# Will this change to a Trainium2 kernel pass its check?

The kernel runs 3 model parts in a row (qformer, siglip, santa) on the 8 cores of one Trainium2 chip. It is written with Tile and Bass and kept as a source tree under src/, which a build step joins into one file. The check builds it, runs it in the instruction-level simulator with the race detector on, and compares the outputs with a reference. The source before the change passes.

## The change

~~~diff
--- a/src/common/exchange.py
+++ b/src/common/exchange.py
@@ -21,27 +21,30 @@
             route = self.route(arm.logical, arm.logical ^ 1)
             for dst, src in sends:
                 self.cc.remote_dma(dst, src, remote_sem=self.slots[name], **route)
-            total = len(sends) * bin(route["dma_engine_mask"]).count("1")
+            total = len(sends) * engines(route)
         self.cc.wait_inc(self.slots[name], total, acquire=list(self.posts[name]))
     def to_half(self, name, sends):
-        slot = self.slots[name]
+        slot, sent = self.slots[name], self.slots[name + " sent"]
         for arm in self.kit.tc.SwitchCoreId([mybir.EngineType.Pool], n=NODE):
             rank = arm.logical % CORES
-            for other in range(rank % 2, CORES, 2):
+            done = total = 0
+            for other in sorted(range(rank % 2, CORES, 2), key=lambda o: o // 4 == rank // 4):
+                route = self.route(arm.logical, arm.logical - rank + other)
                 for dst, src in sends(rank // 2):
-                    self.cc.remote_dma(dst, src, remote_sem=slot, **self.route(arm.logical, arm.logical - rank + other))
-            arrivals = [(len(sends(o // 2)), self.route(o, rank)["dma_engine_mask"]) for o in range(rank % 2, CORES, 2)]
-            total = sum(n * bin(mask).count("1") for n, mask in arrivals)
+                    self.cc.remote_dma(dst, src, remote_sem=slot, local_sem=sent, **route)
+                    done += engines(route)
+                total += len(sends(other // 2)) * engines(self.route(arm.logical - rank + other, arm.logical))
+            sources = [src for _, src in sends(rank // 2)]
+            self.cc.wait_inc(sent, done, acquire_for_writing=sources, block_collective=True)
             self.cc.wait_inc(slot, total, acquire=list(self.posts[name]))
     def to_first(self, name, sends):
         slot = self.slots[name]
-        masks = {rank: self.route(rank, 0)["dma_engine_mask"] for rank in range(CORES)}
         for arm in self.kit.tc.SwitchCoreId([mybir.EngineType.Pool], n=NODE):
             rank = arm.logical % CORES
             for dst, src in sends(rank):
                 self.cc.remote_dma(dst, src, remote_sem=slot, **self.route(arm.logical, arm.logical - rank))
             if rank == 0:
-                total = sum(len(sends(r)) * bin(masks[r]).count("1") for r in range(CORES))
+                total = sum(len(sends(r)) * engines(self.route(r, 0)) for r in range(CORES))
                 self.cc.wait_inc(slot, total, acquire=list(self.posts[name]))
     @staticmethod
     def route(here, there):
@@ -51,6 +54,8 @@
         return {"pid": address.pnc, "routing_id": address.rid, "dma_engine_mask": mask}
     def close(self):
         self.context.__exit__(None, None, None)
+def engines(route):
+    return bin(route["dma_engine_mask"]).count("1")
 def gather(dst, src, pattern, **sizes):
     return "repeat", dst, src, pattern, sizes
 def scatter(dst, src, pattern, **sizes):
--- a/src/qformer/plan.py
+++ b/src/qformer/plan.py
@@ -87,6 +87,7 @@
             "values": [self.cv[:, 4:8, :]],
             "mix1": [self.all1_a[:, :, :], self.all1_b[:, :, :]],
             "mix2": [self.mixT2[:, :, :]],
+            "mix2 sent": [],
             "parts": [self.parts[:, :]],
             "xn0": [self.all_xn0[:, :, :]],
         }
--- a/src/schedule.py
+++ b/src/schedule.py
@@ -43,8 +43,8 @@
         wires = Exchange(kit, two.posts(one))
         qformer.rows_out(kit, one, wires)
         siglip.attend(kit, two, wires, stream, one.all_xn0)
+        siglip.feed_forward(kit, two, wires, stream, one.all_y0)
         qformer.output(kit, one)
-        siglip.feed_forward(kit, two, wires, stream, one.all_y0)
         siglip.hand_over(kit, two, wires, three)
         wires.close()
         wires = Exchange(kit, three.posts(two))
~~~

## Review

The change rewrites to_half in src/common/exchange.py with a new "sent" semaphore, adds a "mix2 sent" slot in src/qformer/plan.py, and moves siglip.feed_forward ahead of qformer.output in src/schedule.py. How does src/common/exchange.py allocate slots, semaphores and posts, and how do to_half and the other sends wait at present?

~~~text
$ cat -n src/common/exchange.py | sed -n '1,75p'
1	from concourse import mybir
2	from concourse.libnrt import PhysicalAddress, get_dma_mask_from_physical, logical_to_physical_core_id
3	from src.common.mesh import CORES
4	GROUP = [list(range(CORES))]
5	NODE = 128
6	class Exchange:
7	    def __init__(self, kit, posts):
8	        self.kit, self.posts = kit, posts
9	        shared = [ap for aps in posts.values() for ap in aps]
10	        self.context = kit.tc.collective(replica_groups=GROUP, shared_outs=shared, sems=len(posts))
11	        self.cc = self.context.__enter__()
12	        self.slots = dict(zip(posts, self.cc.sems, strict=True))
13	    def post(self, name, sends):
14	        total = 0
15	        for kind, dst, src, pattern, sizes in sends:
16	            form = {kind: pattern, "sizes": sizes}
17	            total += self.cc.remote_dma_broadcast_einops(dst, src, remote_sem=self.slots[name], **form)
18	        self.cc.wait_inc(self.slots[name], total, acquire=list(self.posts[name]))
19	    def swap(self, name, sends):
20	        for arm in self.kit.tc.SwitchCoreId([mybir.EngineType.Pool], n=NODE):
21	            route = self.route(arm.logical, arm.logical ^ 1)
22	            for dst, src in sends:
23	                self.cc.remote_dma(dst, src, remote_sem=self.slots[name], **route)
24	            total = len(sends) * bin(route["dma_engine_mask"]).count("1")
25	        self.cc.wait_inc(self.slots[name], total, acquire=list(self.posts[name]))
26	    def to_half(self, name, sends):
27	        slot = self.slots[name]
28	        for arm in self.kit.tc.SwitchCoreId([mybir.EngineType.Pool], n=NODE):
29	            rank = arm.logical % CORES
30	            for other in range(rank % 2, CORES, 2):
31	                for dst, src in sends(rank // 2):
32	                    self.cc.remote_dma(dst, src, remote_sem=slot, **self.route(arm.logical, arm.logical - rank + other))
33	            arrivals = [(len(sends(o // 2)), self.route(o, rank)["dma_engine_mask"]) for o in range(rank % 2, CORES, 2)]
34	            total = sum(n * bin(mask).count("1") for n, mask in arrivals)
35	            self.cc.wait_inc(slot, total, acquire=list(self.posts[name]))
36	    def to_first(self, name, sends):
37	        slot = self.slots[name]
38	        masks = {rank: self.route(rank, 0)["dma_engine_mask"] for rank in range(CORES)}
39	        for arm in self.kit.tc.SwitchCoreId([mybir.EngineType.Pool], n=NODE):
40	            rank = arm.logical % CORES
41	            for dst, src in sends(rank):
42	                self.cc.remote_dma(dst, src, remote_sem=slot, **self.route(arm.logical, arm.logical - rank))
43	            if rank == 0:
44	                total = sum(len(sends(r)) * bin(masks[r]).count("1") for r in range(CORES))
45	                self.cc.wait_inc(slot, total, acquire=list(self.posts[name]))
46	    @staticmethod
47	    def route(here, there):
48	        source, target = logical_to_physical_core_id(here), logical_to_physical_core_id(there)
49	        address = PhysicalAddress.from_phys(target)
50	        mask = get_dma_mask_from_physical(source, target)
51	        return {"pid": address.pnc, "routing_id": address.rid, "dma_engine_mask": mask}
52	    def close(self):
53	        self.context.__exit__(None, None, None)
54	def gather(dst, src, pattern, **sizes):
55	    return "repeat", dst, src, pattern, sizes
56	def scatter(dst, src, pattern, **sizes):
57	    return "rearrange", dst, src, pattern, sizes
~~~

The change moves one line in src/schedule.py, so the stage order around it matters. Which stages run before and after siglip.feed_forward and qformer.output?

~~~text
$ cat -n src/schedule.py | sed -n '1,75p'
1	from concourse import mybir
2	from concourse.bass import ds
3	from src.common.arena import Arena
4	from src.common.consts import Consts
5	from src.common.exchange import Exchange
6	from src.common.kit import Kit
7	from src.common.order import section
8	from src.common.stream import Stream, small
9	from src.qformer import layer as qformer
10	from src.qformer.loads import early_vectors, middle_vectors
11	from src.qformer.loads import late_vectors as qformer_vectors
12	from src.qformer.loads import source as qformer_source
13	from src.qformer.plan import Plan as QformerPlan
14	from src.santa import layer as santa
15	from src.santa.loads import late_vectors as santa_vectors
16	from src.santa.loads import source as santa_source
17	from src.santa.plan import Plan as SantaPlan
18	from src.santa.plan import constants as santa_constants
19	from src.siglip import layer as siglip
20	from src.siglip.loads import late_vectors as siglip_vectors
21	from src.siglip.loads import source as siglip_source
22	from src.siglip.plan import Plan as SiglipPlan
23	def run(tc, ins, outs):
24	    with tc.nc.sbuf_tensor("slab", [128, Arena.total()], mybir.dt.uint8):
25	        kit = Kit(tc, ins, outs, tc.nc.sbuf_base - Arena.total())
26	        kit.consts = Consts(kit)
27	        one = QformerPlan(kit)
28	        two = SiglipPlan(kit, one.end)
29	        three = SantaPlan(kit, two.end, two.pack)
30	        loads = [*qformer_source(kit, one), *siglip_source(kit, two), *santa_source(kit, three)]
31	        vectors = [*qformer_vectors(kit, one, two.pack), *siglip_vectors(kit, two), *santa_vectors(kit, three)]
32	        stream = Stream(kit, between(loads, vectors, "w_co", "w_v of siglip"))
33	        wires = Exchange(kit, one.posts())
34	        start(kit, one, two, three)
35	        stream.batch("w_o")
36	        qformer.self_attention(kit, one, wires)
37	        qformer.source_keys(kit, one, wires)
38	        qformer.first_close(kit, one, wires, stream)
39	        qformer.cross_attention(kit, one, wires)
40	        qformer.feed_forward(kit, one, wires, stream, two.pack)
41	        qformer.hand_over(kit, one, wires, stream)
42	        wires.close()
43	        wires = Exchange(kit, two.posts(one))
44	        qformer.rows_out(kit, one, wires)
45	        siglip.attend(kit, two, wires, stream, one.all_xn0)
46	        qformer.output(kit, one)
47	        siglip.feed_forward(kit, two, wires, stream, one.all_y0)
48	        siglip.hand_over(kit, two, wires, three)
49	        wires.close()
50	        wires = Exchange(kit, three.posts(two))
51	        siglip.rows_out(kit, two, wires)
52	        santa.columns(kit, three, wires, two.all_xn3)
53	        gate = santa.attend(kit, three, wires)
54	        stream.batch("w_o of santa", gate)
55	        siglip.output(kit, two)
56	        santa.finish(kit, three, wires, two.x2_cols)
57	        wires.close()
58	        santa.output(kit, three)
59	def between(loads, vectors, first, last):
60	    names = [name for name, _, _ in loads]
61	    places = range(names.index(first), names.index(last))
62	    size, out = -(-len(vectors) // len(places)), []
63	    for k, load in enumerate(loads):
64	        out.append(load)
65	        if k in places:
66	            at = (k - places[0]) * size
67	            out.append(("vec2", None, vectors[at : at + size]))
68	    return out
69	def start(kit, one, two, three):
70	    with section(kit, "start") as s:
71	        read = s.op("dve", (), kit.dve.memset, three.own32[:, ds(kit.half["dve"], 1)], 0.0)
72	        first, rest = early_vectors(kit, one)
73	        small(s, "vec0", "act", first)
74	        small(s, "vec1", "act", [*rest, *middle_vectors(kit, one)])
75	        kit.consts.build(s)
~~~

The file shows that Exchange zips posts with cc.sems and that shared outs are flattened from the posts; the change gives to_half a second slot, name + " sent". The schedule shows qformer.output stands before siglip.feed_forward. Where is to_half called, and with which names?

~~~text
$ grep -rnE 'to_half|to_first|wires\.(swap|post)|mix2|all_y0' src
src/schedule.py:47:        siglip.feed_forward(kit, two, wires, stream, one.all_y0)
src/common/exchange.py:26:    def to_half(self, name, sends):
src/common/exchange.py:36:    def to_first(self, name, sends):
src/qformer/cross.py:58:    out_a = add_col(s, "dve", plan.mix2_a[:, :], a[:, 0:128], plan.b_cv[:, 0:1], [marks[1]])
src/qformer/cross.py:59:    return out_a, add_col(s, "act", plan.mix2_b[:, :], b[LOW, 0:128], plan.b_cv[LOW, 1:2], [marks[2]])
src/qformer/layer.py:38:    wires.post("mix1", [gather(plan.all1_a[:, :, :], plan.mix1_a[:, :], ROWS), gather(plan.all1_b[:, :, :], plan.mix1_b[:, :], ROWS)])
src/qformer/layer.py:48:    wires.swap("keys", source.key_swap(plan))
src/qformer/layer.py:76:    wires.swap("values", source.value_swap(plan))
src/qformer/layer.py:77:def to_half(plan):
src/qformer/layer.py:79:    return lambda g: [(plan.mixT2[:, g, :], plan.mix2_a[:, :]), (plan.mixT2[third(g), 4 + g // 2, :], plan.mix2_b[:, :])]
src/qformer/layer.py:98:        s.keep([mixed[0]], plan.mix2_a)
src/qformer/layer.py:99:        s.keep([mixed[1]], plan.mix2_b)
src/qformer/layer.py:107:    wires.to_half("mix2", to_half(plan))
src/qformer/layer.py:138:    wires.post("parts", [scatter(plan.parts[:, :], plan.part[:, :], "R (S r) n -> S (R r) n")])
src/qformer/layer.py:153:    wires.post("xn0", [gather(plan.all_xn0[:, :, :], plan.xn0[:, :], "R (t r) n -> S (R r) t n", t=2)])
src/qformer/layer.py:155:    wires.post("y0", [gather(plan.all_y0[:, :, :], plan.y0[:, :], "R (t r) n -> S (R r) t n", t=2)])
src/qformer/layer.py:158:    kit.sp.dma_start(rows, plan.all_y0[:, :, :])
src/qformer/plan.py:71:                "mix2_a": bf(128, c.HALF),
src/qformer/plan.py:72:                "mix2_b": bf(64, c.HALF),
src/qformer/plan.py:79:                "all_y0": bf(128, 2, c.DIM),
src/qformer/plan.py:89:            "mix2": [self.mixT2[:, :, :]],
src/santa/layer.py:20:    wires.post("qkv", [scatter(plan.received[:, :, :], plan.sent[:, :], "R (S b) n -> S b R n")])
src/santa/layer.py:35:    wires.post("mix", [gather(plan.all_mix[:, :, :], plan.mix[:, :], ROWS)])
src/santa/layer.py:45:    wires.to_first("y2", lambda rank: [(plan.all_y2[:, rank, :], plan.y2[:, :])])
src/siglip/layer.py:27:    wires.post("mix3", [scatter(plan.all_a[:, :, :], plan.mix_a[:, :, :], "R p S n -> S p R n"), thin])
src/siglip/layer.py:28:def feed_forward(kit, plan, wires, stream, all_y0):
src/siglip/layer.py:31:        picked = close.pick(s, plan, all_y0)
src/siglip/layer.py:52:        s.rest(all_y0, plan.x, plan.x1, plan.xn, plan.hmT, plan.hid, plan.all_a, plan.all_b, plan.w_o, plan.w_up, plan.w_down)
src/siglip/layer.py:56:    wires.post("parts3", [scatter(plan.parts[:, :], plan.part[:, :], "R (S r) n -> S (R r) n")])
src/siglip/layer.py:72:    wires.post("xn3", [gather(plan.all_xn3[:, :], plan.xn3[:, :], "R r n -> S (R r) n")])
src/siglip/layer.py:73:    wires.post("cols3", [scatter(plan.x2_cols[:, :], plan.y1_wide[:, :], "R r (S n) -> S (R r) n")])
src/siglip/layer.py:75:    wires.post("y1", [gather(plan.all_y1[:, :, :, :], plan.y1[:, :], "R (t r) n -> S t R r n", t=2)])
src/siglip/close.py:6:def pick(s, plan, all_y0):
src/siglip/close.py:7:    return copy(s, "dve", plan.x[:, :], all_y0[:, ds(s.kit.half["dve"], 1), :].squeeze(1))
src/siglip/plan.py:44:            "y0": [before.all_y0[:, :, :]],
~~~

The schedule builds QformerPlan first and hands one.end to SiglipPlan. Where does src/qformer/plan.py place mixT2 and the tensors that to_half sends?

~~~text
$ cat -n src/qformer/plan.py | sed -n '1,80p'
1	from src.common.arena import BF16, F32
2	from src.common.norm import Stats
3	from src.common.softmax import Soft
4	from src.qformer import config as c
5	class Plan:
6	    def __init__(self, kit):
7	        bf = lambda *shape: (list(shape), BF16)
8	        lay = kit.line_up
9	        for name, tensor in lay(
10	            "act",
11	            {
12	                "xs": bf(128, 2, c.DIM),
13	                "x": bf(128, c.DIM),
14	                "xqT": bf(128, c.TILES, c.HALF),
15	                "w_q": bf(128, c.TILES, c.COLS),
16	                "w_k": bf(128, c.TILES, c.COLS),
17	                "w_v": bf(128, c.TILES, c.COLS),
18	                "xsT": bf(128, c.TILES, c.POSITIONS),
19	                "q_a": bf(128, c.HALF),
20	                "q_b": bf(64, c.HALF),
21	                "k_a": bf(128, c.POSITIONS),
22	                "k_b": bf(64, c.POSITIONS),
23	                "v": bf(128, 2, c.COLS),
24	                "p": bf(128, c.HEADS, c.POSITIONS),
25	                "pT": bf(128, c.HEADS * 2, c.HALF),
26	            },
27	        ).items():
28	            setattr(self, name, tensor)
29	        wide = {"cp": bf(128, c.HEADS, c.SOURCE), "cpT": bf(128, c.HEADS * 8, c.HALF)}
30	        self.cp, self.cpT = lay("act", wide, at=3 * c.DIM * 2).values()
31	        self.mem = kit.place("mem", "a0", 0, [128, 4, c.SOURCE_DIM])
32	        self.memT = kit.place("memT", "a1", 0, [128, c.SOURCE_TILES, c.OWN])
33	        self.w_ck, self.w_cv, self.w_o, self.w_co = lay(
34	            "a2",
35	            {
36	                "w_ck": bf(128, c.SOURCE_TILES, c.COLS),
37	                "w_cv": bf(128, c.SOURCE_TILES, c.COLS),
38	                "w_o": bf(128, c.TILES, c.DIM),
39	                "w_co": bf(128, c.TILES, c.DIM),
40	            },
41	        ).values()
42	        self.w_up, self.w_down = lay("a3", {"w_up": bf(128, c.TILES, c.HIDDEN), "w_down": bf(128, c.TILES, c.DIM)}).values()
43	        self.ck_a, self.ck_b, self.cv = lay(
44	            "kv", {"ck_a": bf(128, 2, c.OWN), "ck_b": bf(64, 2, c.OWN), "cv": bf(128, 8, c.COLS)}
45	        ).values()
46	        self.w_cq, self.mixT, self.xn, self.x1T, self.x2T, self.hid, self.cq_a, self.cq_b = lay(
47	            "row",
48	            {
49	                "w_cq": bf(128, c.TILES, c.COLS),
50	                "mixT": bf(128, c.TILES, c.HALF),
51	                "xn": bf(128, c.DIM),
52	                "x1T": bf(128, c.TILES, c.HALF),
53	                "x2T": bf(128, c.TILES, c.HALF),
54	                "hid": bf(128, c.TILES, c.HALF),
55	                "cq_a": bf(128, c.HALF),
56	                "cq_b": bf(64, c.HALF),
57	            },
58	        ).values()
59	        (self.rows,) = lay("act", {"rows0": ([32, c.DIM], F32)}, at=12288).values()
60	        self.wire(kit)
61	        self.vectors(kit)
62	    def wire(self, kit):
63	        bf = lambda *shape: (list(shape), BF16)
64	        placed = kit.line_up(
65	            "wire",
66	            {
67	                "mix1_a": bf(128, c.HALF),
68	                "mix1_b": bf(64, c.HALF),
69	                "all1_a": bf(128, 8, c.HALF),
70	                "all1_b": bf(64, 8, c.HALF),
71	                "mix2_a": bf(128, c.HALF),
72	                "mix2_b": bf(64, c.HALF),
73	                "mixT2": bf(128, c.TILES, c.HALF),
74	                "part": bf(128, c.DIM),
75	                "parts": bf(128, c.DIM),
76	                "xn0": bf(32, c.DIM),
77	                "all_xn0": bf(128, 2, c.DIM),
78	                "y0": bf(32, c.DIM),
79	                "all_y0": bf(128, 2, c.DIM),
80	            },
~~~

The moved line is siglip.feed_forward in src/schedule.py, which now runs ahead of qformer.output and takes one.all_y0. What does src/siglip/layer.py read, write and release in feed_forward and attend?

~~~text
$ cat -n src/siglip/layer.py | sed -n '1,80p'
1	from src.common.exchange import gather, scatter
2	from src.common.matmul import preload, warm
3	from src.common.order import section
4	from src.santa import attention as keys_ahead
5	from src.santa import config as after
6	from src.siglip import attention, close, fold, mlp
7	from src.siglip import config as c
8	def attend(kit, plan, wires, stream, received):
9	    with section(kit, "siglip_attention") as s:
10	        warm(s, 14, 0)
11	        arrived = attention.arrive(s, plan, received)
12	        gate = s.gate(arrived[0])
13	        q_out, k_out, v_done, scored = attention.project(s, plan, arrived)
14	        turned, exps, mixed = attention.attend(s, plan, scored, v_done)
15	        preload(s, kit.ACT.Gelu_apprx_tanh)
16	        evacuated, copied = attention.send_copies(s, plan, mixed)
17	        s.keep(copied, plan.mix_a, plan.mix_b)
18	        for n, bank in enumerate((1, 2, 5, 6)):
19	            s.banks([turned[n]], bank)
20	        s.banks([evacuated[0]], 4)
21	        s.banks([evacuated[1]], 3)
22	        s.banks([exps[3]], 7, 0)
23	        s.rest(received, plan.hT, plan.w_q, plan.w_k, plan.w_v, plan.q, plan.k, plan.v, plan.p, plan.pT)
24	        s.rest(plan.pack.cols, *plan.soft.tensors, kit.consts.eye, kit.consts.zeros, kit.consts.spill)
25	    stream.batch("w_o of siglip", gate)
26	    thin = scatter(plan.all_b[:, :], plan.mix_b[:, :, :], "R i S n -> S (R i) n")
27	    wires.post("mix3", [scatter(plan.all_a[:, :, :], plan.mix_a[:, :, :], "R p S n -> S p R n"), thin])
28	def feed_forward(kit, plan, wires, stream, all_y0):
29	    with section(kit, "siglip_feed_forward") as s:
30	        rows = (5, 6, 7)
31	        picked = close.pick(s, plan, all_y0)
32	        close.residual(s, plan, rows, picked)
33	        sums, banks = (3, 4, 2), (6, 7, 0, 1, 5)
34	        mlp.start(s, plan, sums)
35	        warm(s, 10, 0)
36	        projected = close.project(s, plan, rows)
37	        gate = s.gate(projected[0])
38	        kept, normed = close.norm(s, plan, rows, (0, 1, 7), projected, lambda: warm(s, 14, 1))
39	        hid = [mlp.up(s, plan, 0, banks[0], each=normed), mlp.up(s, plan, 1, banks[1])]
40	        mlp.residual(s, plan, sums, kept)
41	        for m in range(2, c.HIDDEN_TILES):
42	            hid.append(mlp.up(s, plan, m, banks[m % 5], [hid[m - 5]] if m >= 5 else ()))
43	            mlp.down(s, plan, m - 2, sums, hid[m - 2])
44	        for m in (c.HIDDEN_TILES - 2, c.HIDDEN_TILES - 1):
45	            summed = mlp.down(s, plan, m, sums, hid[m])
46	        preload(s, kit.ACT.Exp)
47	        out = mlp.finish(s, plan, sums, summed)
48	        s.keep(out, plan.part)
49	        for mark, bank in zip(out, sums):
50	            s.banks([mark], bank)
51	        s.banks([hid[-1]], *banks)
52	        s.rest(all_y0, plan.x, plan.x1, plan.xn, plan.hmT, plan.hid, plan.all_a, plan.all_b, plan.w_o, plan.w_up, plan.w_down)
53	        s.rest(plan.b_o, plan.b_down, plan.pack.cols, *plan.stats.tensors)
54	        s.rest(*kit.consts.close, *kit.consts.quarter, kit.consts.zeros, kit.consts.spill)
55	    stream.batch("w_qkv of santa", gate)
56	    wires.post("parts3", [scatter(plan.parts[:, :], plan.part[:, :], "R (S r) n -> S (R r) n")])
57	def hand_over(kit, plan, wires, next_plan):
58	    with section(kit, "siglip_fold") as s:
59	        keys = keys_ahead.past_keys(s, next_plan, (0, 1), (6, 7), "act")
60	        rows = fold.rows(s, plan, (3, 4, 2))
61	        warm(s, 16, 0)
62	        done = fold.hand_over(s, plan, after.EPS, rows)
63	        wide = fold.widen(s, plan, rows)
64	        s.keep([done], plan.xn3)
65	        s.keep(rows, plan.y1)
66	        s.keep([wide], plan.y1_wide)
67	        s.banks(rows, 3, 4, 2)
68	        s.banks([done], 0)
69	        s.banks(keys, 6, 7)
70	        s.rest(plan.parts, plan.y1, next_plan.k, next_plan.kT, *plan.stats.tensors[:4])
71	        s.rest(kit.consts.fold, kit.consts.eye, kit.consts.power, kit.consts.zeros)
72	    wires.post("xn3", [gather(plan.all_xn3[:, :], plan.xn3[:, :], "R r n -> S (R r) n")])
73	    wires.post("cols3", [scatter(plan.x2_cols[:, :], plan.y1_wide[:, :], "R r (S n) -> S (R r) n")])
74	def rows_out(kit, plan, wires):
75	    wires.post("y1", [gather(plan.all_y1[:, :, :, :], plan.y1[:, :], "R (t r) n -> S t R r n", t=2)])
76	def output(kit, plan):
77	    kit.sp.dma_start(kit.outs[1][:, :], plan.all_y1[:, :, :, :].rearrange("t R r n -> (t R r) n"))
~~~

The plan for SigLIP lists "y0": [before.all_y0] at line 44 and the Q-Former plan lists mix2 at line 89. How is the SigLIP plan placed in the slab, and what lies over all_y0, mix2_a and mix2_b?

~~~text
$ cat -n src/siglip/plan.py | sed -n '1,70p'
1	from src.common.arena import BF16, F32
2	from src.common.norm import Stats
3	from src.common.softmax import Soft
4	from src.common.vectors import Pack
5	from src.siglip import config as c
6	class Plan:
7	    def __init__(self, kit, vec_at):
8	        bf = lambda *shape: (list(shape), BF16)
9	        lay = kit.line_up
10	        for name, tensor in {
11	            **lay("a4", {f"w_{n}": bf(128, c.TILES, c.COLS) for n in "qkv"}),
12	            **lay("a2", {"s_w_o": bf(128, c.TILES, c.DIM)}),
13	            **lay("a1", {"s_w_up": bf(128, c.TILES, c.HIDDEN)}),
14	            **lay("a0", {"s_w_down": bf(128, c.HIDDEN_TILES, c.DIM)}),
15	            **lay(
16	                "act",
17	                {
18	                    "hT": bf(128, c.TILES, c.POSITIONS),
19	                    "s_q": bf(c.HEAD, c.HEADS, c.POSITIONS),
20	                    "s_k": bf(c.HEAD, c.HEADS, c.POSITIONS),
21	                    "s_v": bf(128, 2, 3 * c.HEAD),
22	                    "s_p": bf(128, 4, c.POSITIONS),
23	                    "s_pT": bf(128, c.HEADS, 2, c.POSITIONS),
24	                },
25	            ),
26	            **lay("kv", {"s_xn": bf(128, c.DIM), "hmT": bf(128, c.TILES, c.HALF), "s_hid": bf(128, c.HIDDEN_TILES, c.HALF)}),
27	            **lay("row", {"x": bf(128, c.ONCE), "x1": bf(128, c.DIM)}),
28	            **lay("wire", {"s_mix_a": bf(128, 8, c.HALF), "s_mix_b": bf(c.THIN, 8, c.HALF), "s_all_a": bf(128, 8, c.HALF),
29	                           "s_all_b": bf(128, c.HALF), "s_part": bf(128, c.DIM), "s_parts": bf(128, c.DIM)}, at=20352),
30	            **lay("wire", {"xn3": bf(16, c.DIM), "all_xn3": bf(128, c.DIM), "x2_cols": bf(128, 256),
31	                           "y1_wide": bf(16, 2048), "y1": bf(32, c.DIM)}),
32	        }.items():
33	            setattr(self, name.removeprefix("s_"), tensor)
34	        self.all_y1 = kit.nc.dram_tensor("all_y1", [2, 8, 16, c.DIM], BF16)
35	        self.pack = Pack(kit, "pack", vec_at, c.PACKED)
36	        at = vec_at + Pack.size(sum(c.PACKED.values()))
37	        self.b_o, self.b_down = lay("vec", {"s_b_o": bf(1, c.DIM), "s_b_down": bf(1, c.DIM)}, at).values()
38	        at += 2 * 2 * c.DIM
39	        self.soft = Soft(kit, "ss", "vec", at, 128, 4)
40	        self.stats = Stats(kit, "sn", "vec", at + Soft.size(4), 128, 6)
41	        self.end = at + Soft.size(4) + Stats.size(6)
42	    def posts(self, before):
43	        return {
44	            "y0": [before.all_y0[:, :, :]],
45	            "mix3": [self.all_a[:, :, :], self.all_b[:, :]],
46	            "parts3": [self.parts[:, :]],
47	            "xn3": [self.all_xn3[:, :]],
48	            "cols3": [self.x2_cols[:, :]],
49	        }
~~~

The to_half rewrite waits with acquire_for_writing and block_collective on a local semaphore. The remote_dma and wait_inc used by Exchange come from kit.tc.collective. Where does the Tile Python source define wait_inc and the collective's own argument rules?

~~~text
$ grep -rnE 'def wait_inc|class TileCollective|TileCollectiveCtx|block_collective' lib/concourse/tile.py
(library or docs, not printed)
~~~

The SigLIP plan places y1_wide in the "wire" group like mix2_a, so reuse matters later. The grep pointed to lib/concourse/tile.py lines 603 to 806. What does a wait_inc with block_collective=True execute, hold and require?

~~~text
$ cat -n lib/concourse/tile.py | sed -n '603,682p'
(library or docs, not printed)
~~~

The same grep pointed to wait_inc at lib/concourse/tile.py line 727 and to its return at line 806. What does the method do with acquire, acquire_for_writing and a slot?

~~~text
$ cat -n lib/concourse/tile.py | sed -n '683,762p'
(library or docs, not printed)
~~~

The library text showed that a wait with block_collective=True executes on Pool, and that a point-to-point send with local_sem adds one for each engine that its masks name. The hazards named are the rewriting of mix2_a and mix2_b after the sends, and the order of the all_y0 copy against stream batches and overwrites. How does src/common/stream.py queue its batches?

~~~text
$ cat -n src/common/stream.py | sed -n '1,70p'
1	from src.common.order import RING, section
2	class Stream:
3	    def __init__(self, kit, loads):
4	        self.kit, self.todo, self.turn = kit, list(loads), 0
5	    def batch(self, until, gate=None):
6	        kit = self.kit
7	        with section(kit, "stream") as s:
8	            if gate is not None:
9	                kit.sp.wait_ge(kit.lines.gate, gate)
10	            name, vectors = None, {}
11	            while name != until:
12	                name, tensor, parts = self.todo.pop(0)
13	                if name.startswith("vec"):
14	                    vectors.setdefault(name, []).extend(t for t, _, _ in parts)
15	                    for _, dst, src in parts:
16	                        s.mark(name, kit.sp.dma_start(dst, src), 16)
17	                    continue
18	                marks = []
19	                for dst, src in parts:
20	                    line = f"load{self.turn % RING}"
21	                    self.turn += 1
22	                    if s.count.get(line):
23	                        s.wait("sp", (line, s.count[line]))
24	                    marks.append(s.mark(line, kit.sp.dma_start(dst, src), 16))
25	                s.keep(marks, tensor)
26	            for line, tensors in vectors.items():
27	                s.keep([(line, s.count[line])], *unique(tensors))
28	def unique(tensors):
29	    return {id(tensor): tensor for tensor in tensors}.values()
30	def small(s, line, queue, loads):
31	    for _, dst, src in loads:
32	        mark = s.mark(line, s.engines[queue].dma_start(dst, src), 16)
33	    s.keep([mark], *unique(tensor for tensor, _, _ in loads))
34	def by_rows(name, tensor, src):
35	    return name, tensor, [(tensor[:, :, :], src.rearrange("(k p) n -> p k n", p=128))]
36	def by_blocks(name, tensor, src):
37	    return name, tensor, [(tensor[:, :, :], src.rearrange("(p k) n -> p k n", p=128))]
38	def row(tensor, src, at=0):
39	    rows, n = tensor.shape[0], src.shape[0]
40	    src = src.unsqueeze(0)
41	    return tensor, tensor[:, at : at + n], src if rows == 1 else src.to_broadcast([rows, n])
~~~

How are the "wire" regions placed in src/common/arena.py, and how large is "wire"?

~~~text
$ cat -n src/common/arena.py | sed -n '1,60p'
1	from concourse import mybir
2	BF16, F32 = mybir.dt.bfloat16, mybir.dt.float32
3	ZONES = {
4	    "const": 5120,
5	    "vec": 23552,
6	    "act": 21760,
7	    "a0": 22528,
8	    "a1": 22528,
9	    "a2": 26880,
10	    "a3": 18432,
11	    "a4": 9216,
12	    "kv": 7168,
13	    "row": 11264,
14	    "wire": 33792,
15	    "out": 4096,
16	}
17	class Arena:
18	    def __init__(self, nc, slab):
19	        self.nc, self.base, self.at = nc, slab, {}
20	        offset = 0
21	        for name, size in ZONES.items():
22	            self.at[name] = (offset, size)
23	            offset += size
24	        self.size = offset
25	        self.banks = [nc.alloc_psum_tensor(f"bank{i}", [128, 512], F32) for i in range(8)]
26	    @staticmethod
27	    def total():
28	        return sum(ZONES.values())
29	    def place(self, name, zone, at, shape, dtype=BF16):
30	        start, size = self.at[zone]
31	        need = mybir.dt.size(dtype)
32	        for n in shape[1:]:
33	            need *= n
34	        assert at % 32 == 0 and at + need <= size, (name, zone, at, need, size)
35	        return self.nc.alloc_sbuf_tensor_at(name, list(shape), dtype, offset=self.base + start + at)
36	    def line_up(self, zone, items, at=0):
37	        placed = {}
38	        for name, (shape, dtype) in items.items():
39	            placed[name] = self.place(name, zone, at, shape, dtype)
40	            need = mybir.dt.size(dtype)
41	            for n in shape[1:]:
42	                need *= n
43	            at += (need + 31) // 32 * 32
44	        return placed
45	    def f32(self, bank):
46	        return self.banks[bank][:, :]
47	    def bf16(self, bank):
48	        return self.banks[bank][:, :].bitcast(BF16)
~~~

all_y0 ends at 18944 if HALF is 128 and DIM is 768, below the 20352 of the second "wire" group, which likely holds. Which lines set HALF, DIM and TILES?

~~~text
$ grep -rnE 'collective_sem_count|TileContext|^ *(HALF|DIM|TILES|HEADS|CORES|POSITIONS)\b|HALF.*=|DIM.*=|issue_after|manual_schedule|add_manual_dep|barrier' src
src/common/mesh.py:3:CORES = 8
src/qformer/config.py:1:DIM = 768
src/qformer/config.py:2:TILES = DIM // 128
src/qformer/config.py:3:HALF = 128
src/qformer/config.py:4:POSITIONS = 256
src/qformer/config.py:6:HEADS = 3
src/qformer/config.py:10:SOURCE_DIM = 1408
src/qformer/plan.py:59:        (self.rows,) = lay("act", {"rows0": ([32, c.DIM], F32)}, at=12288).values()
src/santa/config.py:1:DIM = 2048
src/santa/config.py:2:TILES = DIM // 128
src/santa/config.py:6:HEADS = 16
src/siglip/config.py:1:DIM = 1152
src/siglip/config.py:2:TILES = DIM // 128
src/siglip/config.py:5:HALF = 128
src/siglip/config.py:6:POSITIONS = 256
src/siglip/config.py:8:HEADS = 2
src/siglip/plan.py:29:                           "s_all_b": bf(128, c.HALF), "s_part": bf(128, c.DIM), "s_parts": bf(128, c.DIM)}, at=20352),
src/siglip/attention.py:4:DIMS = slice(0, c.HEAD)
~~~

DIM is 768, HALF 128 and TILES 6 for the Q-Former, and DIM is 1152 for SigLIP, so x2_cols lies at 4608 to 5120 of "wire", on mix2_a and mix2_b. The code behind the ready signal was not opened; the class text alone describes it. Does the changed kernel pass on the check?

## Verdict

1. The change counts completion of the mix2 sends on "mix2 sent" and puts siglip.feed_forward ahead of qformer.output.
2. Overwrite: in "wire", mix2_a and mix2_b lie at 4608 to 5120 (256+256+2048+2048, then 2x256). x2_cols of src/siglip/plan.py lies there too (2304+2304, 512 long), and peers write it in cols3. This weighs most. The wait in to_half executes on Pool inside the sending arm, ahead of the second exchange's ready signal on the same token, so no peer can write early.
3. Count: done adds engines(route) per send, as the class text requires. Arrivals use the sender's own route to the receiver. The wait counts this core's own sends, not arrivals.
4. Order: feed_forward and output both read all_y0 (15872 to 18944). SigLIP's "wire" tiles end at 11520 or start at 20352. The SP batch waits for a gate after projected[0], and close.pick reads all_y0, not the output copy, so no cycle is seen; mlp.py and close.project stay unread.

Forecast: passes.

## The check

~~~text
tile_stack_qformer_siglip_santa.py: 38 modules, 1736 lines
Relative error of output 0 in the simulator: 4.840e-03
Relative error of output 1 in the simulator: 5.903e-03
Relative error of output 2 in the simulator: 6.645e-03
1 passed
~~~

## What the pass rests on

The kernel passed; whether the wait on "mix2 sent" is what held it is not shown by a pass. Which lines of lib/concourse/race_detector.pyi say when SemaphoreRace or RaceCondition is raised, and how a wait on a semaphore with several increments is judged?

~~~text
$ grep -rnE 'SemaphoreRace|RaceCondition|wait|local_sem|happens' lib/concourse/race_detector.pyi
(library or docs, not printed)
~~~

Which lines of lib/concourse/open_sends.py work out where Bacc puts resets?

~~~text
$ grep -rnE 'def |bacc_resets|next run|SwitchCoreId|core switch' lib/concourse/open_sends.py
(library or docs, not printed)
~~~

The .pyi list names SemaphoreRace as a kind of RaceCondition but states no rule for a wait with several increments, and the open_sends.py list gave names such as _where_bacc_resets. What does the check report when the executed wait on "mix2 sent" alone is taken away?

The executed wait on "mix2 sent" is the guard that ends the reads of mix2_a and mix2_b before later sends and ready signals, and it announces that slot's increments to Tile. Without it, Tile does not know of done increments on ring place 4, which "y1" of the third exchange takes. Its wait then likely counts old increments as arrivals and passes early, so siglip.output reads all_y1 while peers still write it. The bytes of mix2_a and mix2_b also lose their wait against x2_cols.

~~~diff
--- a/src/common/exchange.py
+++ b/src/common/exchange.py
@@ -35,7 +35,6 @@
                     done += engines(route)
                 total += len(sends(other // 2)) * engines(self.route(arm.logical - rank + other, arm.logical))
             sources = [src for _, src in sends(rank // 2)]
-            self.cc.wait_inc(sent, done, acquire_for_writing=sources, block_collective=True)
             self.cc.wait_inc(slot, total, acquire=list(self.posts[name]))
     def to_first(self, name, sends):
         slot = self.slots[name]
~~~

The build likely goes through and the race detector stops the run with a data race or a semaphore race, most likely at the all_y1 read behind the "y1" wait or at the reused mix2 bytes.

~~~text
tile_stack_qformer_siglip_santa.py: 38 modules, 1735 lines
E   concourse.tile_slot_turns.TwoHolders: two holders share a slot of the ring of collective semaphores, or a kept semaphore: I-3338, InstRemoteDMABroadcastHostgenTriggerAnt from src/common/exchange.py:17 uses it while I-1285, InstRemoteDMAHostgenTriggerAnt from src/common/exchange.py:34 counts on it or has left its count. Wait for it by wait_inc or KeptSemaphore.wait before it is taken again (take_collective_slots also takes) or, for a slot, raise collective_sem_count
1 failed
~~~

## Why

In src/common/exchange.py, to_half counts the mix2 sends on the slot "mix2 sent" and waits for that count on Pool, inside the arm that sent. The changed kernel passed. With only that wait removed, the check stopped with TwoHolders: a broadcast at line 17 used a slot on which a send at line 34 counted or had left its count. The runs do not isolate whether the wait's execution matters, whether it protects mix2_a and mix2_b from x2_cols, or what moving feed_forward contributes.

The forecast slipped in holding that Tile would not know of the increments without the wait; the message names the very send that left them.

In these runs, the kernel passed where each slot named by to_half's sends had a wait_inc, as in the earlier source, and was refused where one had none and a later broadcast used it.

Read before the verdict: src/common/exchange.py:1-75, src/schedule.py:1-75, src/qformer/plan.py:1-80, src/siglip/layer.py:1-80, src/siglip/plan.py:1-70, lib/concourse/tile.py:603-682, lib/concourse/tile.py:683-762, src/common/stream.py:1-70, src/common/arena.py:1-60.
